# Will this change to a Trainium2 kernel pass its check?

The kernel runs 3 model parts in a row (pythia1b, helium, granmoe) on the 8 cores of one Trainium2 chip. It is written with Tile and Bass and kept as a source tree under src/, which a build step joins into one file. The check builds it, runs it in the instruction-level simulator with the race detector on, and compares the outputs with a reference. The source before the change passes.

## The change

~~~diff
--- a/src/granmoe/body.py
+++ b/src/granmoe/body.py
@@ -7,15 +7,14 @@
 from src.pythia1b import finish as p_finish
 from src.pythia1b import second
 FILL = 2
-def decode(k, lane_1, meanwhile):
+def decode(k, lane_1):
     k.act.preload_act_table_set("natural_log_exp_and_others")
     late, lane_0 = second.down_late(k, (0, 1, 2, 3)), h_finish.fold_on_dve(k, 0)
     values = prepare.sort_values(k)
     squared = project.inputs(k, 6)
     take(lane_1)
     h_body.send_lane(k, 1)
-    meanwhile(k)
-    project.root(k, 7, squared)
+    project.root(k, 4, squared)
     projected = project.products(k, 5)
     take(late, FILL)
     project.keep(k, 5, projected)
@@ -27,13 +26,13 @@
     take(values)
     take(lane_0)
     folded = h_finish.fold(k, 1, 0)
-    attend.sums(k, (6, 7), powers)
+    attend.sums(k, (6, 5), powers)
     halves = [(slice(96 * n, 96 * n + 96), k.a[f"rows_h{n}"][:, :OWN]) for n in range(2)]
     k.pieces_h = to_rows(k, k.a["own_h"], halves, 2, ("act", "dve"), folded, k.folded_h)
-    mixed = attend.mix(k, 5)
+    mixed = attend.mix(k, 1)
     k.part_z = attend.output(k, 4, mixed)
     finish.residual(k, 6)
 def late_rows(k):
-    p_finish.open_late(k, (5, 7))
-    k.pieces_late = p_finish.rows_late(k, (5, 7))
+    p_finish.open_late(k, (5, 0))
+    k.pieces_late = p_finish.rows_late(k, (5, 0))
 
--- a/src/helium/body.py
+++ b/src/helium/body.py
@@ -1,10 +1,12 @@
 from src.common import exchange
 from src.common.exchange import arrival, sent
 from src.common.fold import to_rows
-from src.common.shapes import EARLY
+from src.common.shapes import EARLY, OWN
 from src.helium import down, gate_up, norm
 from src.pythia1b import finish
 DOWN_BANKS = (0, 1, 2, 3)
+EARLY_BANK = 7
+LAST_BANK = 7
 def squares(k, lane):
     norm.squares(k, lane, sent(k, "part_b0"), sent(k, "part_b1"))
 def inputs(k):
@@ -15,7 +17,9 @@
 def gate_and_up(k):
     k.joined, k.gated = [None] * 7, [None] * 7
     k.act.preload_act_table_set("natural_log_exp_and_others")
+    opened = finish.residual(k, "early", EARLY_BANK)
     filled = gate_up.together(k, (0, 1, 2))
+    folded_early = finish.fold_early(k, EARLY_BANK, opened)
     norm.root(k, 1)
     k.act.preload_act_table_set("silu_and_others")
     gate_up.scale(k, 0, filled)
@@ -23,19 +27,21 @@
     for f in range(4):
         gate_up.join(k, f)
         gate_up.scale(k, f + 2, filled if f == 0 else gate_up.single(k, f + 2))
+        if f == 1:
+            early_rows(k, folded_early)
     gate_up.join(k, 4)
     gate_up.join(k, 5)
     gate_up.scale(k, 6, gate_up.single(k, 6))
     gate_up.join(k, 6)
     k.gate_up_done = k.now("pe")
+def early_rows(k, folded):
+    (k.piece_early,) = to_rows(k, k.a["own_early"], [(slice(0, EARLY), k.a["rows_early"][:, :OWN])], EARLY_BANK, ("act",), folded)
 def down_first(k):
     for d in range(3):
         down.product(k, d, DOWN_BANKS[d], range(6))
-    opened = finish.residual(k, "early", 4)
     for d in range(8):
-        bank = DOWN_BANKS[d % 4]
+        bank = LAST_BANK if d == 7 else DOWN_BANKS[d % 4]
         down.keep_part(k, d, bank, down.product(k, d, bank, range(6, 7) if d < 3 else range(7)), "act")
-    k.folded_early = finish.fold_early(k, 4, opened)
 def down_lane(k, lane):
     for n, d in enumerate(range(8 + lane, 16, 2)):
         bank = DOWN_BANKS[n % 4]
@@ -44,6 +50,4 @@
 def send_lane(k, lane):
     send = exchange.lane_of(k.a["send_h"], lane)
     exchange.scatter(k, f"part_h{lane}", send, k.a[f"recv_h{lane}"], k.now("act"), k.now("dve"), arrival(k, "gated"))
-def early_rows(k):
-    (k.piece_early,) = to_rows(k, k.a["own_early"], [(slice(0, EARLY), k.a["piece_early"])], 5, ("act",), k.folded_early)
 
--- a/src/pythia1b/plan.py
+++ b/src/pythia1b/plan.py
@@ -29,16 +29,15 @@
     ("recv_y0", "act", 6144, (P, 8, HALF), BF16, "down_b", "gate_up"),
     ("recv_y1", "act", 9216, (P, 8, HALF), BF16, "down_b", "gate_up"),
     ("send_early", "w1", 56832, (P, TILES, EARLY), BF16, "down_b", "hdown"),
-    ("recv_early", "act", 16896, (P, 8, 2 * EARLY), BF16, "down_b", "hdown"),
+    ("recv_early", "act", 16896, (P, 8, 2 * EARLY), BF16, "down_b", "gate_up"),
     ("send_late", "w1", 26624, (P, TILES, LATE), BF16, "hdown", "decode"),
     ("recv_late", "w1", 42496, (P, 8, 2 * LATE), BF16, "hdown", "decode"),
     ("own_b", "const", 4096, (P, 2, HALF), BF16, "down_b", "decode"),
-    ("own_early", "const", 4864, (P, 2, EARLY), BF16, "hdown", "decode"),
+    ("own_early", "const", 4864, (P, 2, EARLY), BF16, "gate_up", "gate_up"),
     ("fold_tmp", "act", 12288, (P, 2, 2 * EARLY), F32, "down_b", "decode"),
     ("piece_b", "act", 67712, (96, 2, OWN), BF16, "down_a", "hdown"),
-    ("piece_early", "w1", 37376, (P, OWN), BF16, "hdown", "decode"),
     ("rows_b", "act", 36864, (96, 2, 2048), BF16, "down_a", "gate_up"),
-    ("rows_early", "w1", 28672, (P, 2048), BF16, "hdown", "final"),
+    ("rows_early", "act", 45056, (P, 2048), BF16, "gate_up", "gate_up"),
     ("rows_late", "w1", 32768, (LATE, 2048), BF16, "hdown", "final"),
     ("gains", "const", 0, (P, 88), F32, "front", "final"),
     ("rows_8", "const", 4096, (9, 1024), BF16, "front", "front"),
--- a/src/schedule.py
+++ b/src/schedule.py
@@ -20,18 +20,18 @@
         layer_two(k)
         finish_first(k, section)
         store.rows_landed(k, section, "rows_b")
+        store.rows_landed(k, section, "rows_early", k.piece_early)
     store.prompt_b(k)
+    store.prompt_early(k)
     with k.open("second") as section:
         forget_first(k)
         end_of_layer_two(k)
         layer_three(k)
-        store.rows_landed(k, section, "rows_early")
         section.finish("rows_h0", k.pieces_h[0])
         section.finish("rows_h1", k.pieces_h[1])
         section.finish("g_part recv_z", k.part_z)
         section.finish("g_rows", k.residual_kept)
         section.finish("rows_late", *k.pieces_late)
-    store.prompt_early(k)
     stored(k, "rows_h0", store.helium_0)
     stored(k, "rows_h1", store.helium_1)
     stored(k, "rows_late", store.prompt_late)
@@ -51,7 +51,6 @@
     section.finish("hid_a", k.hid_ready[0, 7])
     section.finish("mix_t", k.mixed)
     section.finish("own_b", k.folded_b)
-    section.finish("own_early", k.folded_early)
     section.finish("f_q f_k f_v", k.weights_folded)
     section.finish("keys_t", k.keys_repeated)
     section.finish("recv_y0 recv_y1", k.h_in_ready[1, 7])
@@ -64,7 +63,7 @@
     section.finish_loads("g_wo")
 def forget_first(k):
     k.hid_ready, k.joined = {key: None for key in k.hid_ready}, [None] * 7
-    k.mixed = k.folded_early = k.keys_repeated = k.cleared = k.kept = None
+    k.mixed = k.keys_repeated = k.cleared = k.kept = None
 def stored(k, rows, out):
     with k.open(rows) as section:
         store.rows_landed(k, section, rows)
@@ -103,22 +102,19 @@
     h_body.inputs(k)
     exchange.signal(k, "read", k.kept, *k.squared, k.h_in_ready[1, 7])
     h_body.gate_and_up(k)
+    exchange.to_root(k, [from_first_columns(k, "rows_early", k.piece_early, arrival(k, "y1"))])
     exchange.signal(k, "gated", k.gate_up_done)
     prepare.clear_parts(k)
     h_body.down_first(k)
     exchange.gather(k, "x", k.a["send_x"], k.a["recv_x"], k.shared, arrival(k, "read"))
 def end_of_layer_two(k):
-    k.stream.feed(g_load.past(k, "v_past", "v_stage"))
+    k.stream.feed(g_load.past(k, "v_past", "v_stage"), sent(k, "rows_early"))
     take(h_body.down_lane(k, 0))
     h_body.send_lane(k, 0)
-    h_body.early_rows(k)
-def early_rows_to_root(k):
-    early = exchange.Job("rows_early", [row_transfer(k.a["piece_early"], k.a["rows_early"])], (k.piece_early, arrival(k, "gated")))
-    exchange.to_root(k, [early])
 def layer_three(k):
     lane_1 = h_body.down_lane(k, 1)
     take(lane_1, 2)
-    g_body.decode(k, lane_1, early_rows_to_root)
+    g_body.decode(k, lane_1)
     second.send_late(k, k.late_parts, arrival(k, "gated"))
     g_body.late_rows(k)
     z = exchange.Job("z", [(lambda rank: k.a["recv_z"][:, rank, :], k.a["g_part"])], (k.part_z,), from_root=False)
~~~

## Review

The diff moves the early rows into the gate_up phase, into new memory of the act region, and into PSUM bank 7. In which order do the sections of src/schedule.py run?

~~~text
$ cat -n src/schedule.py | sed -n '1,80p'
1	from src.common import consts, exchange, store, vectors
2	from src.common.exchange import arrival, row_transfer, sent
3	from src.common.kit import take
4	from src.common.shapes import OWN
5	from src.granmoe import body as g_body
6	from src.granmoe import finish as g_finish
7	from src.granmoe import load as g_load
8	from src.granmoe import prepare
9	from src.granmoe import project
10	from src.helium import body as h_body
11	from src.helium import load as h_load
12	from src.pythia1b import load, norm, prompt, second
13	def run(k):
14	    with k.open("constants", ends=("pool",)):
15	        consts.emit(k)
16	        norm.constants(k)
17	        prepare.constants(k)
18	    with k.open("first") as section:
19	        layer_one(k)
20	        layer_two(k)
21	        finish_first(k, section)
22	        store.rows_landed(k, section, "rows_b")
23	    store.prompt_b(k)
24	    with k.open("second") as section:
25	        forget_first(k)
26	        end_of_layer_two(k)
27	        layer_three(k)
28	        store.rows_landed(k, section, "rows_early")
29	        section.finish("rows_h0", k.pieces_h[0])
30	        section.finish("rows_h1", k.pieces_h[1])
31	        section.finish("g_part recv_z", k.part_z)
32	        section.finish("g_rows", k.residual_kept)
33	        section.finish("rows_late", *k.pieces_late)
34	    store.prompt_early(k)
35	    stored(k, "rows_h0", store.helium_0)
36	    stored(k, "rows_h1", store.helium_1)
37	    stored(k, "rows_late", store.prompt_late)
38	    with k.open("final"):
39	        g_finish.fold(k, 1)
40	        exchange.all_sent(k)
41	    store.decoded(k)
42	def finish_first(k, section):
43	    section.finish("hid_b", k.keys_read)
44	    section.finish("h_hid h_root", k.joined[6])
45	    section.finish("h_down w_o w_down", k.now("pe"))
46	    for bank in k.banks[:4]:
47	        section.finish(f"bank{bank.number}", *bank.free)
48	    section.finish("x w_v w_q w_k h_a h_m w_up", k.up_done)
49	    section.finish("w_gate h_up_lo h_up_hi h_in0 h_in1 recv_b0 recv_b1", k.gate_up_done)
50	    section.finish("k_past", k.keys_read)
51	    section.finish("hid_a", k.hid_ready[0, 7])
52	    section.finish("mix_t", k.mixed)
53	    section.finish("own_b", k.folded_b)
54	    section.finish("own_early", k.folded_early)
55	    section.finish("f_q f_k f_v", k.weights_folded)
56	    section.finish("keys_t", k.keys_repeated)
57	    section.finish("recv_y0 recv_y1", k.h_in_ready[1, 7])
58	    section.finish("y_last", k.kept)
59	    section.finish("send_h recv_x", k.now("act"))
60	    section.finish("recv_z", k.parts_cleared)
61	    section.finish("g_x g_mix", k.cleared)
62	    section.finish("x_own", k.small["rest"].now())
63	    section.finish("rows_2", k.small["biases"].now())
64	    section.finish_loads("g_wo")
65	def forget_first(k):
66	    k.hid_ready, k.joined = {key: None for key in k.hid_ready}, [None] * 7
67	    k.mixed = k.folded_early = k.keys_repeated = k.cleared = k.kept = None
68	def stored(k, rows, out):
69	    with k.open(rows) as section:
70	        store.rows_landed(k, section, rows)
71	    out(k)
72	def layer_one(k):
73	    for sp_half, act_half in zip(load.prompt(k, 0), load.prompt(k, 1)):
74	        k.stream.load(k.sp, *sp_half)
75	        k.stream.load(k.act, *act_half)
76	    vectors.load_gains(k)
77	    vectors.load_small(k)
78	    k.stream.feed(load.projections(k) + load.up(k) + load.out(k))
79	    vectors.load_own(k)
80	    k.stream.feed(g_load.projections(k) + g_load.past(k, "k_past", "k_past"))
~~~

src/schedule.py lines 13 to 64 show section first ending in finish_first and rows_landed, with bank finishes for banks 0 to 3. How do layer_two, end_of_layer_two and layer_three run in the old order?

~~~text
$ cat -n src/schedule.py | sed -n '80,135p'
80	    k.stream.feed(g_load.projections(k) + g_load.past(k, "k_past", "k_past"))
81	    prompt.projections(k, prompt.front(k))
82	    k.stream.feed(h_load.gate(k) + h_load.up_low(k), k.k_filled)
83	    prompt.attention_and_up(k)
84	    k.hold(k.pool, k.softmax_done)
85	    project.clear(k)
86	    second.up_first_half(k)
87	    k.stream.feed(h_load.up_high(k), k.up_done)
88	    second.down_second_half(k)
89	    second.turn_keys(k)
90	    k.folded_b = [second.gather_half_b(k, lane) for lane in range(2)][-1]
91	    prepare.repeat_keys(k)
92	    second.down_early(k, range(0, 16, 2))
93	    second.turn_half_b(k, second.RESIDUAL_BANK)
94	    halves = [row_transfer(k.a["piece_b"][:, n, :], k.a["rows_b"][:, n]) for n in range(2)]
95	    exchange.to_root(k, [exchange.Job("rows_b", halves, (*k.pieces_b, arrival(k, "y1")))])
96	    second.send_early(k)
97	    k.stream.feed(h_load.down(k) + g_load.output(k), arrival(k, "y1"), sent(k, "y1"), sent(k, "rows_b"))
98	    project.keep_residual(k)
99	    prepare.load_library(k)
100	    h_body.squares(k, 0)
101	    h_body.squares(k, 1)
102	def layer_two(k):
103	    h_body.inputs(k)
104	    exchange.signal(k, "read", k.kept, *k.squared, k.h_in_ready[1, 7])
105	    h_body.gate_and_up(k)
106	    exchange.signal(k, "gated", k.gate_up_done)
107	    prepare.clear_parts(k)
108	    h_body.down_first(k)
109	    exchange.gather(k, "x", k.a["send_x"], k.a["recv_x"], k.shared, arrival(k, "read"))
110	def end_of_layer_two(k):
111	    k.stream.feed(g_load.past(k, "v_past", "v_stage"))
112	    take(h_body.down_lane(k, 0))
113	    h_body.send_lane(k, 0)
114	    h_body.early_rows(k)
115	def early_rows_to_root(k):
116	    early = exchange.Job("rows_early", [row_transfer(k.a["piece_early"], k.a["rows_early"])], (k.piece_early, arrival(k, "gated")))
117	    exchange.to_root(k, [early])
118	def layer_three(k):
119	    lane_1 = h_body.down_lane(k, 1)
120	    take(lane_1, 2)
121	    g_body.decode(k, lane_1, early_rows_to_root)
122	    second.send_late(k, k.late_parts, arrival(k, "gated"))
123	    g_body.late_rows(k)
124	    z = exchange.Job("z", [(lambda rank: k.a["recv_z"][:, rank, :], k.a["g_part"])], (k.part_z,), from_root=False)
125	    rows = [from_first_columns(k, f"rows_h{n}", k.pieces_h[n]) for n in range(2)]
126	    exchange.to_root(k, [*rows, z, from_first_columns(k, "rows_late", *k.pieces_late)])
127	def from_first_columns(k, rows, *ready):
128	    return exchange.Job(rows, [row_transfer(k.a[rows][:, :OWN], k.a[rows])], ready, from_root=False)
~~~

src/schedule.py leaves the memory map open. Which tiles lie in the act, w1 and const regions of src/pythia1b/plan.py, and from which phase to which phase does each live?

~~~text
$ cat -n src/pythia1b/plan.py | sed -n '1,80p'
1	from src.common.arena import BF16, F32
2	from src.common.shapes import EARLY, HALF, LATE, OWN, P, T, TILES
3	BUFFERS = [
4	    ("x", "w1", 0, (P, 3, 2048), BF16, "front", "front"),
5	    ("w_v", "w1", 12288, (P, 2, 2048), BF16, "front", "qk"),
6	    ("w_q", "w1", 20480, (P, 2, 2048), BF16, "front", "qk"),
7	    ("w_k", "w1", 28672, (P, 2, 2048), BF16, "front", "qk"),
8	    ("h_a", "w1", 36864, (P, TILES, T), BF16, "front", "qk"),
9	    ("h_m", "w1", 49280, (P, TILES, T), BF16, "front", "up"),
10	    ("w_up", "w2", 0, (P, 2, 8192), BF16, "front", "up"),
11	    ("w_o", "w3", 0, (P, 2, 2048), BF16, "front", "decode"),
12	    ("w_down", "w3", 8192, (P, 8, 2048), BF16, "front", "decode"),
13	    ("hid_b", "act", 0, (P, 8, HALF), BF16, "attend", "down_b"),
14	    ("hid_a", "act", 3072, (P, 8, HALF), BF16, "up", "decode"),
15	    ("q_t", "act", 6144, (P, 2, T), BF16, "qk", "attend"),
16	    ("k_t", "act", 7680, (P, 2, T), BF16, "qk", "attend"),
17	    ("trig_raw", "act", 9216, (32, 2, T // 32, 32), BF16, "front", "qk"),
18	    ("junk", "act", 12288, (P, 2048), BF16, "front", "front"),
19	    ("v_r", "act", 13824, (P, 3, OWN), BF16, "qk", "attend"),
20	    ("probs", "act", 11520, (P, 3, T), BF16, "attend", "attend"),
21	    ("probs_t", "act", 9216, (P, 3, T), BF16, "attend", "attend"),
22	    ("mix_t", "act", 15360, (P, 2, T), BF16, "attend", "decode"),
23	    ("rope_tab", "act", 16896, (64, 2, T), BF16, "front", "attend"),
24	    ("rope_tmp", "act", 18432, (64, 2, T), F32, "attend", "attend"),
25	    ("x_own", "act", 66176, (P, 3, OWN), BF16, "front", "decode"),
26	    ("send_b", "act", 21504, (P, TILES, HALF), BF16, "down_b", "down_a"),
27	    ("recv_b0", "act", 27648, (P, 8, HALF), BF16, "front", "down_a"),
28	    ("recv_b1", "act", 30720, (P, 8, HALF), BF16, "front", "down_a"),
29	    ("recv_y0", "act", 6144, (P, 8, HALF), BF16, "down_b", "gate_up"),
30	    ("recv_y1", "act", 9216, (P, 8, HALF), BF16, "down_b", "gate_up"),
31	    ("send_early", "w1", 56832, (P, TILES, EARLY), BF16, "down_b", "hdown"),
32	    ("recv_early", "act", 16896, (P, 8, 2 * EARLY), BF16, "down_b", "hdown"),
33	    ("send_late", "w1", 26624, (P, TILES, LATE), BF16, "hdown", "decode"),
34	    ("recv_late", "w1", 42496, (P, 8, 2 * LATE), BF16, "hdown", "decode"),
35	    ("own_b", "const", 4096, (P, 2, HALF), BF16, "down_b", "decode"),
36	    ("own_early", "const", 4864, (P, 2, EARLY), BF16, "hdown", "decode"),
37	    ("fold_tmp", "act", 12288, (P, 2, 2 * EARLY), F32, "down_b", "decode"),
38	    ("piece_b", "act", 67712, (96, 2, OWN), BF16, "down_a", "hdown"),
39	    ("piece_early", "w1", 37376, (P, OWN), BF16, "hdown", "decode"),
40	    ("rows_b", "act", 36864, (96, 2, 2048), BF16, "down_a", "gate_up"),
41	    ("rows_early", "w1", 28672, (P, 2048), BF16, "hdown", "final"),
42	    ("rows_late", "w1", 32768, (LATE, 2048), BF16, "hdown", "final"),
43	    ("gains", "const", 0, (P, 88), F32, "front", "final"),
44	    ("rows_8", "const", 4096, (9, 1024), BF16, "front", "front"),
45	    ("rows_1", "const", 352, (4, P), BF16, "front", "front"),
46	    ("rows_2", "act", 68736, (15, OWN), BF16, "front", "decode"),
47	    ("pick_biases", "act", 69248, (3, P), BF16, "front", "decode"),
48	    ("bias", "const", 928, (P, 20), F32, "front", "final"),
49	    ("stats", "const", 1024, (P, 3, 24), F32, "front", "front"),
50	    ("moments", "const", 1312, (P, 3, 2), F32, "front", "front"),
51	    ("norm_scale", "const", 1344, (P, 3), F32, "front", "front"),
52	    ("act_sums", "const", 1376, (P, 4), F32, "front", "front"),
53	    ("row_max", "const", 1408, (P, 3, 2), F32, "front", "down_a"),
54	    ("row_sum", "const", 1440, (P, 3, 2), F32, "front", "down_a"),
55	]
56	GAIN_A, BIAS_A, GAIN_M, BIAS_M, GAIN_H, GAIN_G = 0, 16, 32, 48, 64, 80
57	B_Q, B_K, B_V, B_O, B_DOWN, B_UP, B_OUT = 0, 2, 4, 6, 8, 10, 18
~~~

rows_early moves to act 45056, own_early to phase gate_up, and recv_early ends at gate_up instead of hdown. Candidate hazards: byte sharing of those tiles, PSUM bank 7, the early folding ahead of gate_up, and the lost gated wait. Which tiles of src/granmoe lie in the act, w1 and const regions, and with which phases?

~~~text
$ grep -rnE '^    \("\w+", "(act|const|w1|w2|w3)"' src/granmoe
src/granmoe/plan.py:6:    ("k_past", "act", 36864, (ROWS, SEQS, LANES * HEAD), BF16, "front", "down_b"),
src/granmoe/plan.py:7:    ("v_stage", "act", 36864, (ROWS, SEQS, LANES * HEAD), BF16, "hdown", "decode"),
src/granmoe/plan.py:8:    ("v_past", "w1", 44544, (ROWS, LANES, SEQS * HEAD), BF16, "hdown", "decode"),
src/granmoe/plan.py:9:    ("g_wq", "act", 49152, (P, TILES, 2 * HEAD), BF16, "front", "up"),
src/granmoe/plan.py:10:    ("g_wk", "act", 51200, (P, TILES, HEAD), BF16, "front", "up"),
src/granmoe/plan.py:11:    ("g_wv", "act", 52224, (P, TILES, HEAD), BF16, "front", "up"),
src/granmoe/plan.py:12:    ("f_tmp", "act", 53248, (P, 2, TILES * HEAD), F32, "front", "up"),
src/granmoe/plan.py:13:    ("g_wo", "w2", 28672, (P, 2, 1024), BF16, "down_b", "final"),
src/granmoe/plan.py:14:    ("keys_t", "act", 49152, (P, PAIRS, COLUMNS), BF16, "down_b", "decode"),
src/granmoe/plan.py:15:    ("f_q", "act", 57984, (P, TILES, 2, 2 * HEAD), BF16, "front", "decode"),
src/granmoe/plan.py:16:    ("f_k", "act", 62080, (P, TILES, 2 * HEAD), BF16, "front", "decode"),
src/granmoe/plan.py:17:    ("f_v", "act", 64128, (P, TILES, 2 * HEAD), BF16, "front", "decode"),
src/granmoe/plan.py:18:    ("recv_z", "w1", 38400, (P, 8, 256), BF16, "hdown", "final"),
src/granmoe/plan.py:19:    ("g_trig", "const", 3264, (P, 2, 32), BF16, "front", "final"),
src/granmoe/plan.py:20:    ("row_trig", "const", 1472, (1, 2, 32), BF16, "front", "front"),
src/granmoe/plan.py:21:    ("parity", "const", 2816, (P, PAIRS, 2, 2), F32, "front", "final"),
src/granmoe/plan.py:22:    ("pick_new", "const", 3008, (NEW + 1, P), BF16, "front", "final"),
src/granmoe/plan.py:23:    ("g_x", "const", 3392, (P, TILES, PADDED), BF16, "up", "decode"),
src/granmoe/plan.py:24:    ("g_sq", "w1", SMALL + 512, (P, TILES, SEQS), BF16, "hdown", "decode"),
src/granmoe/plan.py:25:    ("g_root", "w1", SMALL + 896, (P, SEQS), F32, "hdown", "decode"),
src/granmoe/plan.py:26:    ("g_mask", "w1", SMALL + 992, (P, PAIRS, 2, 2), F32, "hdown", "decode"),
src/granmoe/plan.py:27:    ("g_q", "w1", SMALL + 1184, (P, PAIRS, 2, 2), BF16, "hdown", "decode"),
src/granmoe/plan.py:28:    ("g_ktmp", "w1", SMALL + 1280, (P, PAIRS, 2), F32, "hdown", "decode"),
src/granmoe/plan.py:29:    ("g_v", "w1", SMALL + 1376, (P, SEQS), F32, "hdown", "decode"),
src/granmoe/plan.py:30:    ("g_top", "w1", SMALL + 1472, (P, 2, 48), F32, "hdown", "decode"),
src/granmoe/plan.py:31:    ("g_diff", "w1", SMALL + 1856, (P, LANES, 48), F32, "hdown", "decode"),
src/granmoe/plan.py:32:    ("g_p", "w1", SMALL + 2624, (P, LANES, 48), BF16, "hdown", "decode"),
src/granmoe/plan.py:33:    ("g_tmp", "w1", SMALL + 3008, (P, 3, 48), F32, "hdown", "decode"),
src/granmoe/plan.py:34:    ("g_mix", "const", 3904, (P, 16, 2, 2), BF16, "up", "decode"),
src/granmoe/plan.py:35:    ("g_part", "w1", SMALL + 3584, (P, 256), BF16, "hdown", "final"),
src/granmoe/plan.py:36:    ("g_rows", "w1", SMALL + 4096, (P, 256), F32, "hdown", "final"),
src/granmoe/plan.py:37:    ("g_out", "w1", SMALL + 5120, (P, 256), BF16, "hdown", "final"),
~~~

Which functions of src/pythia1b/finish.py handle the early residual, its fold and its bank?

~~~text
$ grep -rnE '.*' src/pythia1b/finish.py
1:from src.common.exchange import arrival
2:from src.common.fold import sum_parts
3:from src.common.kit import ALU, take
4:from src.common.shapes import CORES, EARLY, HALF, LATE, OWN, P
5:from src.pythia1b.plan import B_OUT
6:ROWS_OF = {
7:    "b": ((1, slice(64, 128), 0), (2, slice(0, 128), 64)),
8:    "early": ((0, slice(0, 128), 0),),
9:}
10:WIDTH = {"b": HALF, "early": EARLY}
11:def residual(k, part, bank):
12:    k.bank(bank)
13:    k.hold(k.pe, k.small["rest"].now())
14:    out, steps = k.a.f32(bank, P, 2, WIDTH[part]), [(j, *row) for j in range(2) for row in ROWS_OF[part]]
15:    for step in steps:
16:        j, n, rows, at = step
17:        x = k.a["x_own"][rows, n, :].rearrange("p (q j) -> p j q", j=2)[:, j, :]
18:        tokens, last = out[:, j, at : at + rows.stop - rows.start], step == steps[-1]
19:        inst = k.pe.matmul(tokens, x, k.a["ident"][rows, rows], start=step == steps[0], stop=last, skip_group_check=True)
20:    return k.done("pe", inst)
21:def _add(k, part, lane, bank, parts, opened):
22:    bias, own = k.a["bias"][:, B_OUT + lane : B_OUT + lane + 1], k.a["own_" + part][:, lane, :]
23:    k.hold(k.dve, opened)
24:    mark = k.done("dve", k.dve.scalar_tensor_tensor(own, k.a.f32(bank, P, 2, WIDTH[part])[:, lane, :], bias, parts, ALU.add, ALU.add))
25:    if lane == 1:
26:        k.release(bank, mark)
27:    return mark
28:def fold_b(k, lane, bank, opened):
29:    k.hold(k.dve, arrival(k, f"part_b{lane}"))
30:    take(sum_parts(k, k.a[f"recv_b{lane}"]))
31:    return _add(k, "b", lane, bank, k.a["fold_tmp"][:, 0, :HALF], opened)
32:def fold_early(k, bank, opened):
33:    k.hold(k.dve, arrival(k, "part_early"))
34:    take(sum_parts(k, k.a["recv_early"]))
35:    return [_add(k, "early", j, bank, k.a["fold_tmp"][:, 0, j * EARLY : (j + 1) * EARLY], opened) for j in range(2)][-1]
36:def open_late(k, banks):
37:    for j, bank in enumerate(banks):
38:        k.bank(bank)
39:        out, lane = k.a.f32(bank, LATE, P), lambda rows: rows.rearrange("p (q j) -> p j q", j=2)[:, j, :]
40:        k.pe.matmul(out, k.a["ident"][:LATE, :LATE], lane(k.a["x_own"][:LATE, 1, :]), start=True, stop=False, skip_group_check=True)
(54 lines in all)
~~~

src/pythia1b/plan.py and src/granmoe/plan.py show that v_stage at act 36864 (phase hdown on) shares the start of rows_b, and keys_t starts at 49152. How do rows_landed, prompt_early and prompt_b of src/common/store.py guard the rows?

~~~text
$ cat -n src/common/store.py | sed -n '1,60p'
1	from src.common.exchange import arrival
2	from src.common.shapes import EARLY, HALF
3	from src.granmoe.config import PADDED, SEQS
4	def rows_landed(k, section, rows, *more):
5	    k.hold(k.sp, arrival(k, rows), *more)
6	    k.sp.clobber_nop([k.sp.lower_ap(k.a[rows])])
7	    section.finish(rows, k.done("sp", k.sp.nop()))
8	def _rows(k, out, rows):
9	    k.sp.dma_start(out=out, in_=rows, cond=k.is_root)
10	def prompt_b(k):
11	    _rows(k, k.outs[0][HALF:, :].rearrange("(n p) d -> p n d", p=96), k.a["rows_b"])
12	def prompt_early(k):
13	    _rows(k, k.outs[0][:EARLY, :], k.a["rows_early"])
14	def prompt_late(k):
15	    _rows(k, k.outs[0][EARLY:HALF, :], k.a["rows_late"])
16	def helium_0(k):
17	    _rows(k, k.outs[1][:96, :], k.a["rows_h0"])
18	def helium_1(k):
19	    _rows(k, k.outs[1][96:, :], k.a["rows_h1"])
20	def decoded(k):
21	    for i in range(4):
22	        (k.act, k.sp)[i % 2].dma_start(out=k.outs[2][:, 256 * i : 256 * i + 256], in_=k.a["g_out"][PADDED * i : PADDED * i + SEQS, :])
~~~

src/common/store.py lines 4 to 7 hold the sp queue for the arrival and clobber the rows. The guard of banks is open. How does src/common/kit.py hold an engine, take and release a bank, and advance steps?

~~~text
$ cat -n src/common/kit.py | sed -n '1,50p'
1	from itertools import islice
2	from concourse import mybir
3	from src.common.order import ENGINES, Bank, Count, Section, hold
4	from src.common.stream import Stream
5	ALU = mybir.AluOpType
6	ACT = mybir.ActivationFunctionType
7	class Kit:
8	    def __init__(self, tc, arena, ins, outs):
9	        self.tc, self.nc, self.a, self.ins, self.outs = tc, tc.nc, arena, ins, outs
10	        self.pe, self.act, self.dve = tc.nc.tensor, tc.nc.scalar, tc.nc.vector
11	        self.pool, self.sp = tc.nc.gpsimd, tc.nc.sync
12	        self.counts = {name: Count(self, "count_" + name) for name in ENGINES}
13	        self.banks = [Bank(b) for b in range(8)]
14	        self.section, self.seen = None, {}
15	        self.stream = Stream(self)
16	        self.small = {name: Count(self, "small_" + name, step=16) for name in ("gains", "trig", "biases", "rest")}
17	        self.loaded, self.ports, self.squared = {}, {}, ()
18	    def all_counts(self):
19	        return [*self.counts.values(), *self.stream.slots, *self.small.values()]
20	    def open(self, name, ends=("pe", "act", "dve")):
21	        return Section(self, name, ends)
22	    def hold(self, engine, *marks):
23	        hold(self, engine, marks)
24	    def done(self, engine, inst):
25	        return self.counts[engine].mark(inst)
26	    def settle(self, engine, inst):
27	        mark = self.done(engine, inst)
28	        self.hold(getattr(self, engine), mark)
29	        return mark
30	    def now(self, engine):
31	        return self.counts[engine].now()
32	    def bank(self, number):
33	        self.hold(self.pe, *self.banks[number].free)
34	        self.banks[number].free = ()
35	    def release(self, number, *marks):
36	        self.banks[number].free += marks
37	def take(steps, n=99):
38	    for _ in islice(steps, n):
39	        pass
~~~

src/common/kit.py lines 32 to 36 make only the PE wait for a bank's released marks. The banks of gate_up are open. In src/helium/gate_up.py, which banks do together, single, scale and join take, and what does scale or join release?

~~~text
$ cat -n src/helium/gate_up.py | sed -n '1,70p'
1	from src.common.kit import ACT, ALU
2	from src.common.shapes import HALF
3	from src.helium.config import tile_rows
4	BANKS = (0, 2, 3, 4, 5, 6, 7)
5	def _weights(k, name, i, lane, f):
6	    if name == "w_gate":
7	        block, load = k.a["w_gate"][:, i, :], k.loaded[f"w_gate{i}"]
8	    elif i < 6:
9	        block, load = k.a["h_up_lo"][:, i, :], k.loaded[f"h_up_lo{i}"]
10	    else:
11	        block, load = k.a["h_up_hi"][:, i - 6, :], k.loaded[f"h_up_hi{i - 6}"]
12	    return block.rearrange("p (j c) -> p j c", j=2)[:, lane, 128 * f : 128 * f + tile_rows(f)], load
13	ORDER = [(lane, i) for lane in range(2) for i in range(6)] + [(lane, i) for i in (6, 7) for lane in range(2)]
14	def _product(k, f, which, lane, i):
15	    w, loaded = _weights(k, ("w_gate", "h_up")[which], i, lane, f)
16	    k.hold(k.pe, k.h_in_ready[lane, i], loaded)
17	    out, first, last = k.a.f32(BANKS[f], tile_rows(f), 2, HALF)[:, which, :], (lane, i) == ORDER[0], (lane, i) == ORDER[-1]
18	    return k.pe.matmul(out, w, k.a[f"h_in{lane}"][:, i, :], start=first and which == 0, stop=last, skip_group_check=True)
19	def together(k, tiles):
20	    for f in tiles:
21	        k.bank(BANKS[f])
22	    for lane, i in ORDER:
23	        for f in tiles:
24	            for which in range(2):
25	                inst = _product(k, f, which, lane, i)
26	    return k.done("pe", inst)
27	def single(k, f):
28	    k.bank(BANKS[f])
29	    for which in range(2):
30	        for lane, i in ORDER:
31	            inst = _product(k, f, which, lane, i)
32	    return k.done("pe", inst)
33	def scale(k, f, filled):
34	    rows = tile_rows(f)
35	    tmp, root = k.a[f"h_tmp{f % 2}"][:rows], k.a["h_root"][:rows].unsqueeze(1).broadcast_to([rows, 2, HALF])
36	    k.hold(k.dve, filled, k.root_ready, k.joined[f - 2] if f > 1 else None)
37	    scaled = k.done("dve", k.dve.tensor_tensor(tmp, k.a.f32(BANKS[f], rows, 2, HALF), root, ALU.mult))
38	    k.release(BANKS[f], scaled)
39	    k.hold(k.act, scaled)
40	    k.gated[f] = k.done("act", k.act.activation(tmp[:, 0, :], tmp[:, 0, :], ACT.Silu))
41	def join(k, f):
42	    tmp = k.a[f"h_tmp{f % 2}"][: tile_rows(f)]
43	    k.hold(k.dve, k.gated[f])
44	    k.joined[f] = k.done("dve", k.dve.tensor_tensor(k.a["h_hid"][: tile_rows(f), f, :], tmp[:, 0, :], tmp[:, 1, :], ALU.mult))
~~~

The row turn is open as well. Which bank, engines and waits does to_rows of src/common/fold.py use, and what does sum_parts write and wait on?

~~~text
$ grep -rnE '.*' src/common/fold.py
1:from src.common.kit import ALU
2:from src.common.shapes import CORES, P
3:def add_parts(k, out, recv):
4:    for r in range(CORES):
5:        last = k.pe.matmul(out, k.a["ident"], recv[:, r, :], start=False, stop=r == CORES - 1, skip_group_check=True)
6:    return k.done("pe", last)
7:def sum_parts(k, recv):
8:    width = recv.shape[-1]
9:    tmp = k.a["fold_tmp"][:, :, :width]
10:    pairs = recv.rearrange("p (q r) t -> p q r t", r=2)
11:    k.hold(k.dve, k.now("dve"))
12:    yield k.settle("dve", k.dve.tensor_tensor(tmp, pairs[:, 0], pairs[:, 1], ALU.add))
13:    for q in range(2, CORES // 2):
14:        yield k.settle("dve", k.dve.tensor_tensor(tmp, tmp, pairs[:, q], ALU.add))
15:    yield k.settle("dve", k.dve.tensor_tensor(tmp[:, 0, :], tmp[:, 0, :], tmp[:, 1, :], ALU.add))
16:def to_rows(k, own, pieces, bank, engines, *ready):
17:    n, one = pieces[0][0].stop - pieces[0][0].start, len(set(engines)) == 1
18:    banks = [bank if one else bank + m for m in range(len(pieces))]
19:    for b in set(banks):
20:        k.bank(b)
21:    k.hold(k.pe, *ready)
22:    outs = [k.a.bf16(bank, n, len(pieces), 2, P)[:, m] if one else k.a.bf16(banks[m], n, 2, P) for m in range(len(pieces))]
23:    turned, marks = [], []
24:    for (tokens, _), out in zip(pieces, outs):
25:        for j in range(2):
26:            last = k.pe.transpose(out[:, j, :], own[:, j, tokens], k.a["ident"])
27:        turned.append(k.done("pe", last))
28:    for m, (_, piece) in enumerate(pieces):
29:        on, copy = (k.dve, k.dve.tensor_copy) if engines[m] == "dve" else (k.act, k.act.copy)
30:        k.hold(on, turned[-1 if one else m])
31:        marks.append(k.done(engines[m], copy(piece.rearrange("p (q j) -> p j q", j=2), outs[m])))
32:    for b in set(banks):
33:        k.release(b, marks[-1] if one else marks[banks.index(b)])
34:    return marks
~~~

The down products and their banks stay open. How do product and keep_part of src/helium/down.py take and release a bank, where three products run in two parts over banks 0 to 2 and the eighth now goes to bank 7?

~~~text
$ cat -n src/helium/down.py | sed -n '1,50p'
1	from src.common.shapes import HALF, P
2	from src.helium.config import HID_TILES, tile_rows
3	FIRST = 168
4	def product(k, d, bank, hidden):
5	    i, j = divmod(d, 2)
6	    if hidden[0] == 0:
7	        k.bank(bank)
8	    out = k.a.f32(bank, P, HALF)
9	    for f in hidden:
10	        k.hold(k.pe, k.loaded[f"h_down{f}"], k.joined[f])
11	        rows = tile_rows(f)
12	        cols = k.a["h_down"][:rows, f, :].rearrange("p (i q j) -> p i j q", i=8, j=2)[:, i, j, :]
13	        last = k.pe.matmul(out, cols, k.a["h_hid"][:rows, f, :], start=f == 0, stop=f == HID_TILES - 1)
14	    return k.done("pe", last)
15	def keep_part(k, d, bank, filled, name):
16	    engine, copy = (k.dve, k.dve.tensor_copy) if name == "dve" else (k.act, k.act.copy)
17	    out = k.a.f32(bank, P, HALF)
18	    k.hold(engine, filled)
19	    if d < 8:
20	        k.shared = k.done(name, copy(k.a["send_x"][:, 24 * d : 24 * d + 24], out[:, FIRST:]))
21	    kept = k.done(name, copy(k.a["send_h"][:, d, :], out))
22	    k.release(bank, kept)
23	    return kept
~~~

The wait on y1 in place of gated, and the last reader of k_past, stay open. In src/pythia1b/second.py, after which marks are y0, y1 and part_early sent, and which banks are held?

~~~text
$ cat -n src/pythia1b/second.py | sed -n '1,80p'
1	from src.common import exchange
2	from src.common.exchange import arrival, both_lanes, lane_of
3	from src.common.fold import to_rows
4	from src.common.shapes import EARLY, HALF
5	from src.granmoe import prepare
6	from src.pythia1b import finish, mlp
7	RESIDUAL_BANK = 1
8	KEY_BANKS = (0, 2, 3, 4)
9	EARLY_TOKENS, LATE_TOKENS = slice(0, EARLY), slice(EARLY, HALF)
10	def up_first_half(k):
11	    for f, bank in enumerate((4, 5, 1, 6, 7, 0, 2, 3)):
12	        mlp.gelu(k, f, 0, bank, mlp.up(k, f, 0, bank))
13	    k.up_done = k.now("pe")
14	    for _ in prepare.fold_weights(k):
15	        pass
16	    k.weights_folded = k.now("dve")
17	def down_second_half(k):
18	    for lane in range(2):
19	        for i in range(8):
20	            d = 2 * i + lane
21	            mlp.down_tiles(k, [d], 1, slice(0, HALF), 4 + i % 4, k.a["send_b"][:, d : d + 1, :])
22	        exchange.scatter(k, f"part_b{lane}", lane_of(k.a["send_b"], lane), k.a[f"recv_b{lane}"], k.now("act"))
23	        if lane == 0:
24	            k.opened_b = finish.residual(k, "b", RESIDUAL_BANK)
25	def turn_keys(k):
26	    transposed = [prepare.transpose_keys(k, group, bank) for group, bank in enumerate(KEY_BANKS)]
27	    k.hold(k.dve, k.weights_folded)
28	    k.hold(k.act, k.weights_folded)
29	    for group, bank in enumerate(KEY_BANKS):
30	        prepare.keep_keys(k, group, bank, transposed[group], ("dve", "act")[group % 2])
31	    k.keys_made = (k.now("dve"), k.now("act"))
32	def gather_half_b(k, lane):
33	    folded = finish.fold_b(k, lane, RESIDUAL_BANK, k.opened_b)
34	    exchange.gather(k, f"y{lane}", k.a["own_b"][:, lane, :], k.a[f"recv_y{lane}"], folded, arrival(k, f"part_b{lane}"), k.keys_read)
35	    return folded
36	def turn_half_b(k, bank):
37	    halves = [(slice(96 * n, 96 * n + 96), k.a["piece_b"][:, n, :]) for n in range(2)]
38	    k.pieces_b = to_rows(k, k.a["own_b"], halves, bank, ("act", "act"), k.folded_b)
39	def down_early(k, tiles):
40	    for d in tiles:
41	        mlp.down_tiles(k, [d, d + 1], 0, EARLY_TOKENS, (5, 6, 7, 4)[d // 2 % 4], k.a["send_early"][:, d : d + 2, :])
42	def send_early(k):
43	    exchange.scatter(k, "part_early", both_lanes(k.a["send_early"]), k.a["recv_early"], k.now("act"), arrival(k, "y1"))
44	def down_late(k, banks):
45	    for n, bank in enumerate(banks):
46	        d = 4 * n
47	        yield from mlp.down_steps(k, range(d, d + 4), 0, LATE_TOKENS, bank, k.a["send_late"][:, d : d + 4, :], step=2)
48	def send_late(k, *after):
49	    exchange.scatter(k, "part_late", both_lanes(k.a["send_late"]), k.a["recv_late"], *after)
50	    k.down_done = k.now("pe")
~~~

y1 is sent after keys_read. Where does src/ set keys_read, read k_past, name the early tiles, and place const tiles from offset 3000 on?

~~~text
$ grep -rnE 'keys_read =|a\["k_past"\]|parts_cleared =|piece_early|folded_early|rows_early|own_early|^    \("\w+", "const", [3-6][0-9]{3},' src
src/schedule.py:28:        store.rows_landed(k, section, "rows_early")
src/schedule.py:54:    section.finish("own_early", k.folded_early)
src/schedule.py:67:    k.mixed = k.folded_early = k.keys_repeated = k.cleared = k.kept = None
src/schedule.py:92:    second.down_early(k, range(0, 16, 2))
src/schedule.py:116:    early = exchange.Job("rows_early", [row_transfer(k.a["piece_early"], k.a["rows_early"])], (k.piece_early, arrival(k, "gated")))
src/common/store.py:13:    _rows(k, k.outs[0][:EARLY, :], k.a["rows_early"])
src/pythia1b/plan.py:35:    ("own_b", "const", 4096, (P, 2, HALF), BF16, "down_b", "decode"),
src/pythia1b/plan.py:36:    ("own_early", "const", 4864, (P, 2, EARLY), BF16, "hdown", "decode"),
src/pythia1b/plan.py:39:    ("piece_early", "w1", 37376, (P, OWN), BF16, "hdown", "decode"),
src/pythia1b/plan.py:41:    ("rows_early", "w1", 28672, (P, 2048), BF16, "hdown", "final"),
src/pythia1b/plan.py:44:    ("rows_8", "const", 4096, (9, 1024), BF16, "front", "front"),
src/pythia1b/second.py:39:def down_early(k, tiles):
src/granmoe/plan.py:19:    ("g_trig", "const", 3264, (P, 2, 32), BF16, "front", "final"),
src/granmoe/plan.py:22:    ("pick_new", "const", 3008, (NEW + 1, P), BF16, "front", "final"),
src/granmoe/plan.py:23:    ("g_x", "const", 3392, (P, TILES, PADDED), BF16, "up", "decode"),
src/granmoe/plan.py:34:    ("g_mix", "const", 3904, (P, 16, 2, 2), BF16, "up", "decode"),
src/granmoe/prepare.py:25:                keys = k.a["k_past"][:, b, HEAD * lane : HEAD * (lane + 1)]
src/granmoe/prepare.py:28:    k.keys_read = k.done("pe", last)
src/granmoe/prepare.py:42:    k.parts_cleared = k.settle("pool", k.pool.memset(k.a["recv_z"], 0.0))
src/helium/body.py:38:    k.folded_early = finish.fold_early(k, 4, opened)
src/helium/body.py:48:    (k.piece_early,) = to_rows(k, k.a["own_early"], [(slice(0, EARLY), k.a["piece_early"])], 5, ("act",), k.folded_early)
src/helium/plan.py:17:    ("send_x", "const", 5632, (P, 192), BF16, "hdown", "decode"),
src/helium/plan.py:21:    ("y_last", "const", 6016, (P, 2, 4, 24), BF16, "gate_up", "decode"),
~~~

The grep showed k_past read at src/granmoe/prepare.py line 25 before keys_read at line 28, and no const tile printed on bytes 4864 to 5376 in gate_up. What does the check print?

## Verdict

1. The change folds and turns the early rows inside gate_up, sends them from rows_early itself, and stores them before section second.
2. Memory: rows_early covers act 45056 to 49152, since 2048 x 2 = 4096 bytes. rows_b ends at 36864 + 8192 = 45056 and keys_t starts at 49152. k_past lay there; gather_half_b sends y1 after keys_read (second.py 34), so the wait on y1 orders the remote writes as gated did.
3. v_stage follows there. The diff makes its load wait for sent rows_early on a sender; on the root it must follow the store. prompt_b has the same overlap, but the wait was not shown, so this is open and likely covered.
4. Bank 7: the PE waits in k.bank for the DVE fold (finish.py 26), the act copy (fold.py 33) and, before the eighth down product, scale (gate_up.py 38); each releases its last read.
5. Deadlock: part_early leaves the pool queue before the rows_early job, and the fold's PE operand is issued first, so no cycle was found.
6. The greatest risk is rows_landed's clobber on senders whose transfer still reads; its write status is unseen. rows_h0 has that pattern. Likely passes.

Forecast: passes.

## The check

~~~text
tile_stack_pythia1b_helium_granmoe.py: 42 modules, 1681 lines
Relative error of output 0 in the simulator: 4.123e-03
Relative error of output 1 in the simulator: 4.885e-03
Relative error of output 2 in the simulator: 4.939e-03
1 passed
~~~

## What the pass rests on

The check printed a pass, with relative errors of 4.123e-03 to 4.939e-03, so the prediction held. On senders the v_stage load may overwrite rows_early while a transfer still reads it. Is the wait on sent rows_early what orders these two accesses?

The wait on sent rows_early in end_of_layer_two guards the first 256 columns of rows_early on senders, where the transfer to the root reads act bytes from 45056 on. v_stage, at act 36864, is loaded by the sp queue over part of the same bytes. On a sender, arrival rows_early is met by a local increment issued after the transfer and not at its end, so rows_landed does not cover it. Without the wait, the v_stage load should race with the transfer's read.

~~~diff
--- a/src/schedule.py
+++ b/src/schedule.py
@@ -108,7 +108,7 @@
     h_body.down_first(k)
     exchange.gather(k, "x", k.a["send_x"], k.a["recv_x"], k.shared, arrival(k, "read"))
 def end_of_layer_two(k):
-    k.stream.feed(g_load.past(k, "v_past", "v_stage"), sent(k, "rows_early"))
+    k.stream.feed(g_load.past(k, "v_past", "v_stage"))
     take(h_body.down_lane(k, 0))
     h_body.send_lane(k, 0)
 def layer_three(k):
~~~

A data race: the race detector likely reports RaceCondition between the sp load of v_stage and the pool engine's remote transfer reading rows_early, on a core other than the root.

~~~text
tile_stack_pythia1b_helium_granmoe.py: 42 modules, 1681 lines
E   concourse.bass_interp.WorkerRaceCondition: Worker process crashed during simulation: 2 (exit code 1), 3 (exit code 1), 4 (exit code 1), 5 (exit code 1), 6 (exit code 1), 7 (exit code 1), 8 (exit code 1)
E   Worker 2 raised bass_rust.RaceCondition: Single-core race (core 1)
E   WRITE(timed_kernel/v_stage_3902) without proper synchronization with prior op READ(timed_kernel/rows_early_2926) that updates sent_rows_early to 16, but this WRITE only waited on sent_rows_early >= 0. The prior op reads the source of core 1's remote-DMA group 8: 0 of 1 directions arrived. Both are SDMA packets (numbered per (queue, engine) ring, over the whole run, in the order their producers registered them): prior is packets on hostgen queue block 1 (after this core's REBASE #1) engines 0,1,2,3,4,5,6,7,8,9,10,11,12,13,14,15 (#8 on engine 0); current is packets on HWDGE queue of SP (qSPDynamicHW) engines 0,1,2,3,4,5,6,7,8,9,10,11,12,13,14,15 (#54 on engine 0): different DMA queues, and nothing but a waited semaphore orders packets across queues. Remedy: wait the earlier DMA's semaphore before issuing the later one.
E   Prior Instruction I-3086 :  PL RemoteDMAHostgenTriggerAnt wait:S[arrived_y1]>=16 out=[dt.bfloat16@timed_kernel/rows_early_2926_set+256:[[2048, 128], [1, 256]]] in=[dt.bfloat16@timed_kernel/rows_early_2926_set:[[2048, 128], [1, 256]]] local_sem_update=SyncUpdate(sync_type='semaphore', id=133, ant_name='sent_rows_early', update_mode='sem-add-imm', update_value=16, update_reg=None) dma_engine_masks=[65535] alu_ops=[0] n_srcs=[1] n_dsts=[1] dst_core_ids=[4] dst_routing_ids=[0] dst_write_sems=[132] dst_write_sem_names=['arrived_rows_early'] src_core_ids=[256] src_read_sems=[256] src_read_sem_names=['']  layer=timed_kernel
E   Current Instruction I-3903 :  SP DMACopy wait:S[DMAHW0_88]>=16 out=[dt.bfloat16@timed_kernel/v_stage_3902_set:[[6144, 80], [256, 24], [1, 256]]] in=[dt.bfloat16@granmoe_v_past_set:[[256, 80], [20480, 24], [1, 256]]] queue=qSPDynamicHW mode=Copy oob_is_err=True cce_op=AluOpType.bypass single_packet=False ant_dge_precooked=True  update:S[stream_2]+=16 layer=timed_kernel
E   Prior READ AP: PhysicalAccessPattern(ap=[[2048, 128], [1, 256]], offset=0, dtype=dt.bfloat16, dynamic_ap_info=None, memref='timed_kernel/rows_early_2926', memsetref='timed_kernel/rows_early_2926_set', shape_register=None, bass_ap=None)
E   Current WRITE AP: PhysicalAccessPattern(ap=[[6144, 80], [256, 24], [1, 256]], offset=0, dtype=dt.bfloat16, dynamic_ap_info=None, memref='timed_kernel/v_stage_3902', memsetref='timed_kernel/v_stage_3902_set', shape_register=None, bass_ap=None)
E   Shadow view of prior READ:1457
E   Shadow view of current WRITE:690
E   Prior Instruction Traceback:
E     File "test_sim_stack_pythia1b_helium_granmoe.py", line 1161, in test_tile_stack_pythia1b_helium_granmoe
E       _rtest()
E     File "test_sim_stack_pythia1b_helium_granmoe.py", line 867, in test_tile_stack_pythia1b_helium_granmoe
E       _ret = tile_stack_pythia1b_helium_granmoe_kernel(tc, ins, outs)
E     File "src/main.py:23, in tile_stack_pythia1b_helium_granmoe_kernel
E       schedule__run(k)
E     File "src/schedule.py:20, in schedule__run
E       schedule__layer_two(k)
E     File "src/schedule.py:105, in schedule__layer_two
E       common_exchange__to_root(k, [schedule__from_first_columns(k, "rows_early", k.piece_early, common_exchange__arrival(k, "y1"))])
E     File "src/common/exchange.py:41, in common_exchange__to_root
E       k.pool.remote_dma(to(rank), source, port.arrived, port.sent, root.pnc, root.rid, mask)
E   Current Instruction Traceback:
E     File "test_sim_stack_pythia1b_helium_granmoe.py", line 1161, in test_tile_stack_pythia1b_helium_granmoe
E       _rtest()
E     File "test_sim_stack_pythia1b_helium_granmoe.py", line 867, in test_tile_stack_pythia1b_helium_granmoe
E       _ret = tile_stack_pythia1b_helium_granmoe_kernel(tc, ins, outs)
E     File "src/main.py:23, in tile_stack_pythia1b_helium_granmoe_kernel
E       schedule__run(k)
E     File "src/schedule.py:28, in schedule__run
E       schedule__end_of_layer_two(k)
E     File "src/schedule.py:111, in schedule__end_of_layer_two
E       k.stream.feed(granmoe_load__past(k, "v_past", "v_stage"))
E     File "src/common/stream.py:18, in feed
E       self.load(self.k.sp, name, out, in_, *after)
E     File "src/common/stream.py:13, in load
E       k.loaded[name] = slot.mark(queue.dma_start(out=out, in_=in_))
E   caused by RuntimeError: in instruction I-3903: OpDebugInfo(OpDebugInfoData { op_name: None, tensorizer_id: None, filename: Some("tile_stack_pythia1b_helium_granmoe.py"), lineno: Some(159), bass_funcname: Some("common_stream__Stream.load"), kernel_name: Some("test_tile_stack_pythia1b_helium_granmoe:timed_kernel"), 
E   (The other workers' errors are in this exception's `raised`, and on stderr.)
1 failed
~~~

## Why

The change moves rows_early to act 45056 and sends its first 256 columns from there, on bytes that v_stage (act 36864) reuses. In src/schedule.py, end_of_layer_two makes the sp queue wait on sent_rows_early before loading v_stage. The changed kernel passed; with that wait alone removed, workers 2 to 8 crashed, and worker 2 printed RaceCondition between the v_stage write and the transfer's read of rows_early. The runs do not isolate the moved PSUM banks, the wait on y1 in place of gated, or the order of prompt_early's store and the root's v_stage load.

In these runs, the v_stage load over a remote transfer's source held with the wait on that transfer's sent semaphore and raced without it, whereas before the change the source, piece_early, lay in w1, apart from v_stage in act.

Read before the verdict: src/schedule.py:1-80, src/schedule.py:80-135, src/pythia1b/plan.py:1-80, src/common/store.py:1-60, src/common/kit.py:1-50, src/helium/gate_up.py:1-70, src/helium/down.py:1-50, src/pythia1b/second.py:1-80.
